# Will this change to a Trainium2 kernel pass its check?

The kernel runs 3 model parts in a row (stable3, qwenmoe, mobilellm) on the 8 cores of one Trainium2 chip. It is written with Tile and Bass and kept as a source tree under src/, which a build step joins into one file. The check builds it, runs it in the instruction-level simulator with the race detector on, and compares the outputs with a reference. The source before the change passes.

## The change

~~~diff
--- a/src/schedule.py
+++ b/src/schedule.py
@@ -35,7 +35,7 @@
     yield from m_plan.value_loads()
     yield from m_plan.out_loads()
     yield from m_plan.mlp_loads()
-HOLDS = {}
+HOLDS = {"q.gate10": "x1.slots", "m.vals": "x2"}
 def start_stream(cx):
     every = list(loads())
     for load in every:
~~~

## Review

The change fills the dictionary HOLDS in src/schedule.py, which was empty, with the entries q.gate10 to x1.slots and m.vals to x2. Where is HOLDS read in src, and where are the four names q.gate10, x1.slots, m.vals and x2 set?

~~~text
$ grep -rnE 'HOLDS|q\.gate|x1\.slots|m\.vals|"x2"|\.slots|"vals|gate10' src
src/qwenmoe/norm.py:9:    cx.q_gates = a.sb("q.gates")
src/qwenmoe/norm.py:13:    bank = a.ps("q.gatesB")
src/qwenmoe/norm.py:16:    cx.q_gatesB, cx.q_pick = a.sb("q.gatesB"), a.sb("q.pick")
src/qwenmoe/output.py:7:    cx.x2_slots = cx.exchange.send("x2", cx.x2_part[:])
src/qwenmoe/output.py:15:    cx.y1_slots = cx.exchange.send("y1.slots", cx.q_part[:].rearrange("p j t -> p (j t)"))
src/qwenmoe/plan.py:6:    Buf("q.gates", (ROUTED,), BF, "setup", "prepare", T),
src/qwenmoe/plan.py:8:    Buf("q.gatesB", (ROUTED, T), F32, "prepare", "q.factors"),
src/qwenmoe/plan.py:9:    Buf("q.xg", (J, T), BF, "q.norm", "q.gateup3"),
src/qwenmoe/plan.py:11:    Buf("q.r", (EXPERTS, T), F32, "q.factors", "q.gateup3"),
src/qwenmoe/plan.py:12:    Buf("q.tmp0", (3, T), F32, "q.gateup0", "q.gateup3"),
src/qwenmoe/plan.py:13:    Buf("q.tmp1", (3, T), F32, "q.gateup0", "q.gateup3"),
src/qwenmoe/plan.py:16:    Buf("x2.part", (CORES, A * 12), BF, "q.down", "x2"),
src/qwenmoe/plan.py:22:    Route("x2", "scatter", (CORES, A * 12), alone=True),
src/qwenmoe/plan.py:23:    Route("y1.slots", "scatter rows", (J * T,)),
src/qwenmoe/plan.py:27:    Bank("q.gatesB", 6, (ROUTED, T)),
src/stable3/output.py:6:    slots = cx.exchange.send("x1.slots", cx.s_part[:].rearrange("p j t -> p (j t)"))
src/stable3/plan.py:20:ROUTES = [Route("x1.slots", "scatter rows", ((A + B) * T,)), Route("x1", "gather rows", ((A + B) * T,))]
src/mobilellm/output.py:12:    cx.y2_slots = cx.exchange.send("y2.slots", part)
src/mobilellm/plan.py:40:    Route("x3.slots", "gather", (CORES, J * 12), alone=True),
src/mobilellm/plan.py:41:    Route("y2.slots", "scatter", (CORES, J * 6), alone=True),
src/mobilellm/plan.py:81:    yield Load("m.vals", (GROUPS, SLOTS * E), pieces(128, GROUPS, 3, _cache("v")))
src/mobilellm/attend.py:33:    bank, vals = a.ps("m.mix"), cx.stream["m.vals"]
src/mobilellm/attend.py:43:    cx.stream.retire("m.vals")
src/mobilellm/oproj.py:15:    cx.x3_slots = cx.exchange.send("x3.slots", cx.x3_part[:])
src/schedule.py:38:HOLDS = {}
src/schedule.py:42:        load.hold = HOLDS.get(load.name)
src/schedule.py:58:    ("q.gateup0", partial(q_gateup.matmuls, name="up", e=0), partial(q_gateup.unit, e=0)),
src/schedule.py:59:    ("q.gateup1", partial(q_gateup.expert, e=1)),
src/schedule.py:60:    ("q.gateup2", partial(q_gateup.expert, e=2)),
src/schedule.py:62:    ("q.gateup3", partial(q_gateup.expert, e=3), tables.log_exp),
src/schedule.py:64:    ("x2", q_output.share),
~~~

HOLDS is set at line 38 of src/schedule.py and read at line 42, and no other line matched it; x1.slots is sent at line 6 of src/stable3/output.py, m.vals is loaded at line 81 of src/mobilellm/plan.py, and "x2" is a step at line 64. No line of src spelled out q.gate10. What order do loads and steps have in src/schedule.py?

~~~text
$ cat -n src/schedule.py | sed -n '1,80p'
1	from contextlib import ExitStack
2	from functools import partial
3	from src.common import consts, tables
4	from src.common.arena import Arena
5	from src.common.exchange import Exchange
6	from src.common.stream import Stream
7	from src.common.warm import warm
8	from src.mobilellm import attend as m_attend
9	from src.mobilellm import mlp as m_mlp
10	from src.mobilellm import oproj as m_oproj
11	from src.mobilellm import output as m_output
12	from src.mobilellm import plan as m_plan
13	from src.mobilellm import prepare as m_prepare
14	from src.mobilellm import qkv as m_qkv
15	from src.qwenmoe import down as q_down
16	from src.qwenmoe import gateup as q_gateup
17	from src.qwenmoe import norm as q_norm
18	from src.qwenmoe import output as q_output
19	from src.qwenmoe import plan as q_plan
20	from src.stable3 import down as s_down
21	from src.stable3 import gateup as s_gateup
22	from src.stable3 import norm as s_norm
23	from src.stable3 import output as s_output
24	from src.stable3 import plan as s_plan
25	class Context:
26	    def __init__(self, tc, ins, outs):
27	        self.tc, self.nc, self.ins, self.outs = tc, tc.nc, ins, outs
28	def loads():
29	    yield from s_plan.gate_up_loads()
30	    yield from s_plan.down_loads()
31	    yield from q_plan.gate_up_loads()
32	    yield from q_plan.down_loads()
33	    yield from m_plan.key_loads()
34	    yield from m_plan.qkv_loads()
35	    yield from m_plan.value_loads()
36	    yield from m_plan.out_loads()
37	    yield from m_plan.mlp_loads()
38	HOLDS = {}
39	def start_stream(cx):
40	    every = list(loads())
41	    for load in every:
42	        load.hold = HOLDS.get(load.name)
43	    cx.stream = Stream(cx, every)
44	def open_exchange(cx):
45	    cx.exchange = Exchange(cx, cx.stack, ROUTES)
46	ROUTES = [*s_plan.ROUTES, *q_plan.ROUTES, *m_plan.ROUTES]
47	BUFFERS = [*consts.BUFFERS, *s_plan.BUFFERS, *q_plan.BUFFERS, *m_plan.BUFFERS, *(r.buffer() for r in ROUTES)]
48	BANKS = [*consts.BANKS, *s_plan.BANKS, *q_plan.BANKS, *m_plan.BANKS]
49	SCHEDULE = (
50	    ("setup", tables.log_exp, open_exchange, s_norm.load, q_norm.load, consts.setup, start_stream, partial(warm, count=80)),
51	    ("s.norm", s_norm.norm, tables.silu, consts.identify, s_norm.residual, m_prepare.load),
52	    ("s.gateup", s_gateup.gateup),
53	    ("prepare", q_norm.prepare, m_prepare.gains, m_prepare.rope_matrix, m_prepare.picks, tables.log_exp),
54	    ("s.down", s_down.down),
55	    ("x1", s_output.share),
56	    ("q.norm", q_norm.norm, q_gateup.start, partial(q_gateup.matmuls, name="gate", e=0)),
57	    ("q.factors", q_norm.factors, tables.silu),
58	    ("q.gateup0", partial(q_gateup.matmuls, name="up", e=0), partial(q_gateup.unit, e=0)),
59	    ("q.gateup1", partial(q_gateup.expert, e=1)),
60	    ("q.gateup2", partial(q_gateup.expert, e=2)),
61	    ("s.out", s_output.rows),
62	    ("q.gateup3", partial(q_gateup.expert, e=3), tables.log_exp),
63	    ("q.down", q_down.down),
64	    ("x2", q_output.share),
65	    ("q.keep", q_down.keep, q_output.send_rest),
66	    ("m.keys", m_prepare.keys),
67	    ("x2.take", q_output.take),
68	    ("m.qkv", m_qkv.tokens, m_qkv.project),
69	    ("m.rotate", m_qkv.rotate),
70	    ("m.scores", m_attend.scores),
71	    ("m.newvals", m_qkv.new_values),
72	    ("m.softmax", m_attend.softmax_rows),
73	    ("m.weights", m_attend.weights),
74	    ("m.values", m_attend.values),
75	    ("m.oproj", m_oproj.oproj),
76	    ("x3", m_oproj.share),
77	    ("y1.sum", q_output.sum_rest),
78	    ("x3.take", m_oproj.take),
79	    ("m.mlp", m_mlp.norm, tables.silu, m_output.own, m_mlp.gateup, m_mlp.down),
80	    ("m.out", m_output.share),
~~~

The same first result left open who reads the hold attribute that line 42 of src/schedule.py stores on a load. Which lines of src use hold, the stream class, retire, or the load class?

~~~text
$ grep -rnE 'hold|class |retire\(|\.issue|start_stream|\.stream\b' src
src/qwenmoe/down.py:7:    w = cx.stream[f"q.down{e}{c}"][:rows]
src/qwenmoe/down.py:23:            cx.stream.retire(f"q.down{e}{c}")
src/qwenmoe/gateup.py:11:        w = cx.stream[f"q.{name}{e}{j // HALF}"]
src/qwenmoe/gateup.py:16:    cx.stream.retire(f"q.{name}{e}0", f"q.{name}{e}1")
src/qwenmoe/plan.py:3:from src.common.stream import Load, pieces
src/stable3/down.py:8:    w = cx.stream[f"s.down{c}"][:rows]
src/stable3/down.py:19:        cx.stream.retire(f"s.down{c}")
src/stable3/gateup.py:9:            w = cx.stream[f"s.{name}{k0}"]
src/stable3/gateup.py:15:            cx.stream.retire(f"s.{name}{k0}")
src/stable3/plan.py:3:from src.common.stream import Load, pieces
src/mobilellm/mlp.py:15:            w = cx.stream[f"m.{name}"][:, j, 128 * m : 128 * (m + 1)]
src/mobilellm/mlp.py:17:    cx.stream.retire(f"m.{name}")
src/mobilellm/mlp.py:29:            w = cx.stream["m.down"][:, m, 128 * j : 128 * (j + 1)]
src/mobilellm/mlp.py:31:    cx.stream.retire("m.down")
src/mobilellm/plan.py:3:from src.common.stream import Load, pieces
src/mobilellm/prepare.py:46:    cx.m_kT, raw = a.sb("m.kT"), cx.stream["m.keys"]
src/mobilellm/prepare.py:57:    cx.stream.retire("m.keys")
src/mobilellm/attend.py:33:    bank, vals = a.ps("m.mix"), cx.stream["m.vals"]
src/mobilellm/attend.py:43:    cx.stream.retire("m.vals")
src/mobilellm/qkv.py:13:    return cx.stream[f"m.{name}"][:, j, lo:hi]
src/mobilellm/qkv.py:23:    cx.stream.retire("m.q", "m.k", "m.v")
src/mobilellm/oproj.py:5:    bank, w = a.ps("m.o"), cx.stream["m.wo"]
src/mobilellm/oproj.py:10:    cx.stream.retire("m.wo")
src/schedule.py:6:from src.common.stream import Stream
src/schedule.py:25:class Context:
src/schedule.py:39:def start_stream(cx):
src/schedule.py:42:        load.hold = HOLDS.get(load.name)
src/schedule.py:43:    cx.stream = Stream(cx, every)
src/schedule.py:50:    ("setup", tables.log_exp, open_exchange, s_norm.load, q_norm.load, consts.setup, start_stream, partial(warm, count=80)),
src/common/base.py:12:class Buf:
src/common/base.py:21:class Bank:
src/common/arena.py:19:class Arena:
src/common/stream.py:5:class Load:
src/common/stream.py:7:        self.name, self.shape, self.pieces, self.hold = name, tuple(shape), list(pieces), None
src/common/stream.py:18:class Stream:
src/common/stream.py:29:            if load.hold and load.hold not in self.cx.exchange.arrivals:
src/common/stream.py:36:            self.tiles[load.name] = self.issue(load, start)
src/common/stream.py:44:        if load.hold:
src/common/stream.py:45:            after(cx, section, cx.exchange.arrivals[load.hold], "the exchange has the DMA engines to itself")
src/common/stream.py:50:    def retire(self, *names):
(45 lines in all)
~~~

Lines 29 and 44 to 45 of src/common/stream.py read hold against cx.exchange.arrivals, and the loads run gate and up, down, keys, qkv, values, out and mlp by lines 28 to 37 of src/schedule.py. How does Stream place, issue, hold and retire loads, and does a held load stop those behind it?

~~~text
$ cat -n src/common/stream.py | sed -n '1,75p'
1	from src.common.arena import RING
2	from src.common.base import BF
3	from src.common.order import after
4	IN_FLIGHT = 5
5	class Load:
6	    def __init__(self, name, shape, pieces):
7	        self.name, self.shape, self.pieces, self.hold = name, tuple(shape), list(pieces), None
8	    @property
9	    def bytes(self):
10	        n = 2
11	        for d in self.shape:
12	            n *= d
13	        return -(-n // 32) * 32
14	def pieces(rows, total, step, source):
15	    for i in range(0, total, step):
16	        cut = slice(i, min(i + step, total))
17	        yield 0, rows, lambda t, cut=cut: t[:, cut], lambda ins, cut=cut: source(ins)[:, cut]
18	class Stream:
19	    def __init__(self, cx, loads):
20	        self.cx, self.loads, self.tiles = cx, loads, {}
21	        self.sems = [cx.tc.alloc_semaphore(f"stream{i}") for i in range(IN_FLIGHT)]
22	        self.next, self.live, self.head = 0, [], 0
23	        self.advance()
24	    def fits(self, start, size):
25	        return all(start + size <= a or b <= start for a, b, _ in self.live)
26	    def advance(self):
27	        while self.next < len(self.loads):
28	            load = self.loads[self.next]
29	            if load.hold and load.hold not in self.cx.exchange.arrivals:
30	                return
31	            start = self.head if self.head + load.bytes <= RING else 0
32	            if not self.fits(start, load.bytes):
33	                return
34	            self.live.append((start, start + load.bytes, load.name))
35	            self.head = start + load.bytes
36	            self.tiles[load.name] = self.issue(load, start)
37	            self.next += 1
38	    def issue(self, load, start):
39	        cx, sem = self.cx, self.sems[self.next % IN_FLIGHT]
40	        tile = cx.arena.ring(load.name, load.shape, BF, start)
41	        with cx.tc.tile_critical(done={(sem, 16 * len(load.pieces)): [tile]}, name=f"load {load.name}") as section:
42	            for lo, hi, view, source in load.pieces:
43	                cx.nc.sync.dma_start(out=view(tile[lo:hi]), in_=source(cx.ins)).then_inc(sem, 16)
44	        if load.hold:
45	            after(cx, section, cx.exchange.arrivals[load.hold], "the exchange has the DMA engines to itself")
46	        return tile
47	    def __getitem__(self, name):
48	        assert name in self.tiles, f"{name} is not loaded yet; live: {[n for _, _, n in self.live]}"
49	        return self.tiles[name]
50	    def retire(self, *names):
51	        for name in names:
52	            del self.tiles[name]
53	        self.live = [x for x in self.live if x[2] not in names]
54	        self.advance()
~~~

The looks so far showed x1.slots and x2 as routes sent through cx.exchange, but not when arrivals gains an entry. What does Exchange do in send, which key enters arrivals, and which semaphore and count does that entry hold?

~~~text
$ cat -n src/common/exchange.py | sed -n '1,80p'
1	from src.common.base import BF, CORES, GROUPS, Buf
2	ROWS = 16
3	WORDS = {
4	    "scatter": dict(rearrange="R p S f -> S p R f"),
5	    "gather": dict(repeat="R p f -> S p R f"),
6	    "scatter rows": dict(rearrange="R (S p) f -> S (R p) f"),
7	    "gather rows": dict(repeat="R p f -> S (R p) f"),
8	}
9	class Route:
10	    def __init__(self, name, kind, shape, alone=False):
11	        self.name, self.kind, self.shape, self.alone = name, kind, shape, alone
12	    def buffer(self):
13	        return Buf(self.name, self.shape, BF, "setup", "end")
14	class Exchange:
15	    def __init__(self, cx, stack, routes):
16	        self.cx, self.routes = cx, {r.name: (i, r) for i, r in enumerate(routes)}
17	        self.dests, self.arrivals = {r.name: cx.arena.sb(r.name) for r in routes}, {}
18	        self.handle = stack.enter_context(
19	            cx.tc.collective(replica_groups=GROUPS, shared_outs=[d[:] for d in self.dests.values()], sems=len(routes))
20	        )
21	    def send(self, name, source):
22	        i, route = self.routes[name]
23	        dest, sem = self.dests[name], self.handle.sems[i]
24	        n = self.handle.remote_dma_broadcast_einops(dest[:], source, remote_sem=sem, **WORDS[route.kind])
25	        self.arrivals[name] = self.handle.wait_inc(sem, n, acquire=[dest[:]], block_collective=route.alone)
26	        self.cx.stream.advance()
27	        return dest
28	def fold(cx, bank, slots, last=True):
29	    for r in range(CORES):
30	        cx.nc.tensor.matmul(bank, cx.eye[:], slots[:, r], start=r == 0, stop=last and r == CORES - 1, skip_group_check=not last)
31	def fold_rows(cx, bank, slots, first=True):
32	    cx.nc.tensor.matmul(bank, cx.rows_of[:], slots, start=first, stop=True, skip_group_check=not first)
~~~

Lines 26 to 37 of src/common/stream.py place loads strictly in order, so a held load stops those behind it, and lines 22 to 25 of src/common/exchange.py record arrivals before line 26 advances. What does after hold, by all the text of src/common/order.py?

~~~text
$ grep -rnE . src/common/order.py
1:from concourse import mybir
2:def after(cx, later, earlier, why):
3:    info = mybir.DependencyInfo(mybir.DependencyClass.Sync, mybir.DependencyReason.DATA)
4:    cx.tc.add_manual_dep(later, earlier.ins.name, info, reason=why)
~~~

Line 40 of src/common/stream.py takes its tile from cx.arena.ring at a start offset chosen at issue, and the hold changes which loads are live at that moment. What does the arena do in ring, how long is RING, and what orders a new tile after the readers of the old bytes?

~~~text
$ cat -n src/common/arena.py | sed -n '1,75p'
1	from src.common.base import P
2	RING = 146 * 1024
3	TOTAL = 206 * 1024
4	BANK = 2048
5	def pack(buffers, stages):
6	    at = {s: i for i, s in enumerate(stages)}
7	    life = {b.name: (at[b.born], at[b.dies]) for b in buffers}
8	    placed, where = [], {}
9	    for b in sorted(buffers, key=lambda b: (life[b.name][0] - life[b.name][1], -b.bytes, b.name)):
10	        lo, hi = life[b.name]
11	        start = 0
12	        for off, size, first, last in sorted(placed):
13	            if first <= hi and lo <= last and off < start + b.bytes and start < off + size:
14	                start = off + size
15	        placed.append((start, b.bytes, lo, hi))
16	        where[b.name] = start
17	        assert RING + start + b.bytes <= TOTAL, f"SBUF plan: {b.name} ends at {RING + start + b.bytes}"
18	    return where
19	class Arena:
20	    def __init__(self, tc, stack, buffers, banks, stages):
21	        self.sbuf = stack.enter_context(tc.sbuf_pool(name="arena", bufs=1))
22	        self.psum = stack.enter_context(tc.psum_pool(name="banks", bufs=1))
23	        self.buffers = {b.name: b for b in buffers}
24	        self.banks = {b.name: b for b in banks}
25	        assert len(self.buffers) == len(buffers) and len(self.banks) == len(banks)
26	        self.where = pack(buffers, stages)
27	        self.made = 0
28	    def tag(self, name):
29	        self.made += 1
30	        return f"{name}_{self.made}".replace(".", "_")
31	    def sb(self, name):
32	        b = self.buffers[name]
33	        return self.sbuf.tile([b.parts, *b.shape], b.dtype, offset=RING + self.where[name], name=self.tag(name))
34	    def ring(self, name, shape, dtype, offset, parts=P):
35	        return self.sbuf.tile([parts, *shape], dtype, offset=offset, name=self.tag(name))
36	    def ps(self, name):
37	        b = self.banks[name]
38	        return self.psum.tile([b.parts, *b.shape], b.dtype, offset=b.bank * BANK, name=self.tag(name))
~~~

The sync queue issues the loads by line 43 of src/common/stream.py, and a wait for x1.slots or x2 would stand on it. Which other lines of src place work on nc.sync or start DMA, and which lines send routes?

~~~text
$ grep -rnE 'nc\.sync|dma_start|exchange\.send|Load\(|^(RING|J|A|B|T|E|HALF|EXPERTS|SLOTS|GROUPS|ROUTED|CORES)\b.*=|_loads|wait_inc|^[A-Z_, ]+ = ' src
src/qwenmoe/down.py:4:PLACES = [("q.y0", 0, 5), ("q.y1", 5, 4), ("q.y2", 9, 4), ("q.y3", 13, 3)]
src/qwenmoe/norm.py:8:    nc.scalar.dma_start(out=cx.q_g[:], in_=cx.ins["qwenmoe_g_m"].rearrange("(p j) -> p j", j=J))
src/qwenmoe/norm.py:10:    nc.scalar.dma_start(out=cx.q_gates[:], in_=cx.ins["qwenmoe_gates"][:, :])
src/qwenmoe/config.py:1:T, D, EPS = 96, 2048, 1e-06
src/qwenmoe/config.py:2:J = D // 128
src/qwenmoe/config.py:3:ROUTED, F = 3, 704 // 2
src/qwenmoe/config.py:4:EXPERTS = ROUTED + 1
src/qwenmoe/config.py:5:ROWS = [128, 128, 96]
src/qwenmoe/config.py:6:STARTS = [0, 128, 256]
src/qwenmoe/config.py:7:NEXT_T, NEXT = 48, 1152
src/qwenmoe/config.py:8:A = NEXT // 128
src/qwenmoe/config.py:9:B = J - A
src/qwenmoe/config.py:10:ALL, PAIR = ("core_a", "core_b", "hbm"), ("core_a", "core_b")
src/qwenmoe/config.py:11:SPEC = {
src/qwenmoe/output.py:7:    cx.x2_slots = cx.exchange.send("x2", cx.x2_part[:])
src/qwenmoe/output.py:15:    cx.y1_slots = cx.exchange.send("y1.slots", cx.q_part[:].rearrange("p j t -> p (j t)"))
src/qwenmoe/output.py:22:    cx.y1 = cx.exchange.send("y1", mine[:])[:].rearrange("p (j t) -> p j t", t=T)
src/qwenmoe/output.py:29:    cx.nc.sync.dma_start(out=cx.outs[1][:, :], in_=y[:])
src/qwenmoe/plan.py:5:BUFFERS = [
src/qwenmoe/plan.py:21:ROUTES = [
src/qwenmoe/plan.py:26:BANKS = [
src/qwenmoe/plan.py:39:HALF = J // 2
src/qwenmoe/plan.py:40:def gate_up_loads():
src/qwenmoe/plan.py:47:                yield Load(f"q.{name}{e}{half}", (HALF, F), pieces(128, HALF, HALF // 2, source))
src/qwenmoe/plan.py:48:def down_loads():
src/qwenmoe/plan.py:54:            yield Load(f"q.down{e}{c}", (D,), pieces(rows, D, D, source))
src/stable3/norm.py:9:        nc.sync.dma_start(out=cx.s_x[:, part], in_=cx.ins["stable3_x"][:, part])
src/stable3/norm.py:12:        nc.scalar.dma_start(out=cx.s_gb[:, i], in_=cx.ins[name].rearrange("(p k) -> p k", k=K))
src/stable3/config.py:1:T, D, EPS = 96, 2560, 1e-06
src/stable3/config.py:2:K = D // 128
src/stable3/config.py:3:F = 6912 // 8
src/stable3/config.py:4:FULL, REST = divmod(F, 128)
src/stable3/config.py:5:CHUNKS = FULL + 1
src/stable3/config.py:6:ROWS = [128] * FULL + [REST]
src/stable3/config.py:7:NEXT = 2048
src/stable3/config.py:8:A, B = NEXT // 128, (D - NEXT) // 128
src/stable3/config.py:9:STEP = 4
src/stable3/config.py:10:ALL = ("core_a", "core_b", "hbm")
src/stable3/config.py:11:SPEC = {
src/stable3/output.py:6:    slots = cx.exchange.send("x1.slots", cx.s_part[:].rearrange("p j t -> p (j t)"))
(126 lines in all)
~~~

Offsets follow load order alone by line 31 of src/common/stream.py; after adds a Sync dependency from load section to wait; the 126-line list was cut before its end, so sync users behind line 6 of src/stable3/output.py stayed unseen. Where do the libraries define add_manual_dep, tile_critical, wait_inc and block_collective?

~~~text
$ grep -rnE 'def (add_manual_dep|tile_critical|wait_inc|remote_dma_broadcast_einops|collective|__enter__|__exit__|_wait_inc.*)\b|block_collective|manual_dep' lib/concourse
(library or docs, not printed)
~~~

The libraries grep pointed to lib/concourse/tile_rust.pyi lines 675 and 849 for add_manual_dep and tile_critical, and to lib/concourse/tile.py lines 607 to 679 for wait and block_collective. Does tile_critical with done let a later load on the same stream semaphore start before the earlier count is reached, and what does it wait for?

~~~text
$ cat -n lib/concourse/tile_rust.pyi | sed -n '840,919p'
(library or docs, not printed)
~~~

Lines 849 to 855 of lib/concourse/tile_rust.pyi give the signature of tile_critical and do not say what done waits for, so the reuse of a stream semaphore stays open, and tile.py was not read. What do the docs say of done, block_collective, wait_inc and add_manual_dep?

~~~text
$ grep -rnE 'done=|`done`|block_collective|wait_inc|add_manual_dep' docs
(library or docs, not printed)
~~~

Line 147 of docs/trainium-docs/programming-models/02-tile.md says done values count from entry and sections can share a semaphore, but its matches did not show how sections overlap. The first libraries grep pointed to lib/concourse/open_sends.py lines 656 and 694. Which orders of sends, waits and other work does it refuse?

~~~text
$ cat -n lib/concourse/open_sends.py | sed -n '636,702p'
(library or docs, not printed)
~~~

The lines read in lib/concourse/open_sends.py do not mention loads on the sync queue. Open remain the step order inside a done section, the wait_inc result that after uses, and sync users in the unseen part of the list. Does the changed kernel pass?

## Verdict

1. The change makes q.gate10 wait for x1.slots and m.vals for x2. Before, HOLDS was empty, so ring space alone delayed placing a load.
2. Load missing: advance stops at a held load (src/common/stream.py 29 to 30), and so do the loads behind it. send records the arrival and then advances (src/common/exchange.py 25 to 26). Steps x1 and x2 (src/schedule.py 55 and 64) precede q.gateup1 (59) and m.values (74), and the m loads behind m.vals likely serve later steps. Closed for the two held loads.
3. Shared ring bytes: line 31 takes the offset from load order and head, line 32 still checks live loads, and line 39 takes the semaphore from the same index. Offsets and indices are unchanged. Closed for placement; the wait on the old tile's readers is Tile's and likely unchanged.
4. Semaphore reuse: the Tile page says values count from a section's entry and sections can share a semaphore. How overlapping sections are kept apart was not read; open, likely safe.
5. Deadlock weighs most: line 45 adds a Sync dependency of the load on the arrival, so sync may block. The send is traced before the load, and q.down loads precede m.vals in load order. Other sync users were not all seen, nor the engine of wait_inc; open, likely no cycle.
6. Refusal: the result of wait_inc was not read for a route without alone; open, likely accepted.
7. The delay likely costs only time.

Forecast: passes.

## The check

~~~text
tile_stack_stable3_qwenmoe_mobilellm.py: 37 modules, 1102 lines
Relative error of output 0 in the simulator: 3.004e-03
Relative error of output 1 in the simulator: 4.558e-03
Relative error of output 2 in the simulator: 5.935e-03
1 passed
~~~

## What the pass rests on

The changed kernel passed, so the hazards left open in the trace did not fire in this run, though the result does not show why. Lines 29 to 30 of src/common/stream.py stop the loads behind a held one. In src/qwenmoe/gateup.py, which lookup needs q.gate10, and which lines retire what stands ahead of it?

~~~text
$ cat -n src/qwenmoe/gateup.py | sed -n '1,45p'
1	from src.common import glu
2	from src.common.matmul import accumulate
3	from src.qwenmoe.config import J, ROUTED, ROWS, STARTS
4	from src.qwenmoe.plan import HALF
5	def start(cx):
6	    cx.q_hid, cx.q_turn, cx.q_gu = cx.arena.sb("q.hid"), 0, {}
7	def matmuls(cx, name, e):
8	    bank = cx.q_gu[name] = cx.arena.ps(f"q.gu{cx.q_turn % 3}")
9	    cx.q_turn += 1
10	    for j in range(J):
11	        w = cx.stream[f"q.{name}{e}{j // HALF}"]
12	        accumulate(cx, [
13	            (bank[:rows, c], w[:, j % HALF, STARTS[c] : STARTS[c] + rows], cx.q_xg[:, j], j == 0 and c == 0, j == J - 1)
14	            for c, rows in enumerate(ROWS)
15	        ])
16	    cx.stream.retire(f"q.{name}{e}0", f"q.{name}{e}1")
17	def unit(cx, e):
18	    tmp = cx.arena.sb(f"q.tmp{e % 2}")
19	    spans = ((slice(0, 2), ROWS[0]), (slice(2, 3), ROWS[2]))
20	    for span, rows in spans:
21	        glu.gate(cx, tmp[:rows, span], cx.q_gu["gate"][:rows, span], cx.q_r[:rows, ROUTED])
22	    for span, rows in spans:
23	        glu.up(cx, cx.q_hid[:rows, e, span], tmp[:rows, span], cx.q_gu["up"][:rows, span], cx.q_r[:rows, e])
24	def expert(cx, e):
25	    matmuls(cx, "gate", e)
26	    matmuls(cx, "up", e)
27	    unit(cx, e)
~~~

The same result also left open the order of the qwenmoe loads, since only lines 40, 47, 48 and 54 of the load functions in src/qwenmoe/plan.py had been matched. Which loads stand ahead of q.gate10 and which behind it, and does the first expert lie wholly ahead?

~~~text
$ cat -n src/qwenmoe/plan.py | sed -n '1,60p'
1	from src.common.base import BF, CORES, F32, Bank, Buf
2	from src.common.exchange import Route
3	from src.common.stream import Load, pieces
4	from src.qwenmoe.config import A, D, EXPERTS, F, J, ROUTED, ROWS, STARTS, T
5	BUFFERS = [
6	    Buf("q.gates", (ROUTED,), BF, "setup", "prepare", T),
7	    Buf("q.g", (J,), BF, "setup", "q.norm"),
8	    Buf("q.gatesB", (ROUTED, T), F32, "prepare", "q.factors"),
9	    Buf("q.xg", (J, T), BF, "q.norm", "q.gateup3"),
10	    Buf("q.sq", (J, T), BF, "q.norm", "q.factors"),
11	    Buf("q.r", (EXPERTS, T), F32, "q.factors", "q.gateup3"),
12	    Buf("q.tmp0", (3, T), F32, "q.gateup0", "q.gateup3"),
13	    Buf("q.tmp1", (3, T), F32, "q.gateup0", "q.gateup3"),
14	    Buf("q.hid", (EXPERTS, 3, T), BF, "q.norm", "q.down"),
15	    Buf("q.pick", (12,), BF, "prepare", "x2.take", T),
16	    Buf("x2.part", (CORES, A * 12), BF, "q.down", "x2"),
17	    Buf("q.part", (J, T), BF, "q.keep", "y1.sum"),
18	    Buf("y1.mine", (J * T,), BF, "y1.sum", "y1.rows", 16),
19	    Buf("q.y", (D,), BF, "y1.rows", "end", T),
20	]
21	ROUTES = [
22	    Route("x2", "scatter", (CORES, A * 12), alone=True),
23	    Route("y1.slots", "scatter rows", (J * T,)),
24	    Route("y1", "gather rows", (J * T,)),
25	]
26	BANKS = [
27	    Bank("q.gatesB", 6, (ROUTED, T)),
28	    Bank("q.stats", 3, (T,)),
29	    *[Bank(f"q.gu{b}", b, (3, T)) for b in range(3)],
30	    Bank("q.y0", 4, (5, T)),
31	    Bank("q.y1", 5, (4, T)),
32	    Bank("q.y2", 6, (4, T)),
33	    Bank("q.y3", 7, (3, T)),
34	    Bank("x2.sum", 0, (A, 12)),
35	    *[Bank(f"y1.sum{i}", b, (512,), F32, 16) for i, b in enumerate((6, 7, 0))],
36	    Bank("q.out6", 6, (8, 128), BF, T),
37	    Bank("q.out7", 7, (8, 128), BF, T),
38	]
39	HALF = J // 2
40	def gate_up_loads():
41	    for e in range(EXPERTS):
42	        for name in ("gate", "up"):
43	            for half in range(2):
44	                def source(ins, name=name, e=e, half=half):
45	                    w = ins[f"qwenmoe_w_{name}"][e] if e < ROUTED else ins[f"qwenmoe_w_s{name[0]}"][:, :]
46	                    return w.rearrange("(p j) f -> p j f", j=J)[:, HALF * half : HALF * (half + 1)]
47	                yield Load(f"q.{name}{e}{half}", (HALF, F), pieces(128, HALF, HALF // 2, source))
48	def down_loads():
49	    for e in range(EXPERTS):
50	        for c, rows in enumerate(ROWS):
51	            def source(ins, e=e, c=c, rows=rows):
52	                w = ins["qwenmoe_w_down"][e] if e < ROUTED else ins["qwenmoe_w_sd"][:, :]
53	                return w[STARTS[c] : STARTS[c] + rows, :]
54	            yield Load(f"q.down{e}{c}", (D,), pieces(rows, D, D, source))
~~~

The pass likewise did not show which loads stand behind m.vals, although step x2 precedes m.keys in src/schedule.py. What do lines 60 to 105 of src/mobilellm/plan.py list as the sizes and the order of the mobilellm loads?

~~~text
$ cat -n src/mobilellm/plan.py | sed -n '50,105p'
50	    Bank("m.v", 5, (KV * E,), BF, 12),
51	    Bank("m.newk", 1, (36,)),
52	    Bank("m.rope", 3, (ROWS,)),
53	    Bank("m.vrows", 5, (E,), F32, ROWS),
54	    Bank("m.scores", 4, (S + 2,), F32, ROWS),
55	    Bank("m.pT3", 3, (SLOTS // 2, ROWS), BF),
56	    Bank("m.pT1", 1, (SLOTS // 2, ROWS), BF),
57	    Bank("m.mix", 0, (ROWS,)),
58	    Bank("m.o", 5, (J, 12)),
59	    Bank("m.stats3", 3, (T,)),
60	    Bank("m.gate", 1, (M, T)),
61	    Bank("m.up", 2, (M, T)),
62	    Bank("m.down", 4, (J, T)),
63	    Bank("y2.sum", 5, (J * 6,)),
64	    Bank("m.out0", 0, (8, 128), BF, T),
65	    Bank("m.out3", 3, (8, 128), BF, T),
66	]
67	def _rows(name):
68	    return lambda ins: ins[f"mobilellm_{name}"][:, :].rearrange("(j p) f -> p j f", p=128)
69	def _cache(name):
70	    def source(ins):
71	        flat = ins[f"mobilellm_{name}_past"][:, :, :, :].rearrange("b k s e -> (b k s e)")
72	        return flat.rearrange("(g q f) -> q g f", q=128, f=SLOTS * E)
73	    return source
74	def key_loads():
75	    yield Load("m.keys", (GROUPS, SLOTS * E), pieces(128, GROUPS, 3, _cache("k")))
76	def qkv_loads():
77	    yield Load("m.q", (J, Q), pieces(128, J, 3, _rows("w_q")))
78	    yield Load("m.k", (J, KV * E), pieces(128, J, 9, _rows("w_k")))
79	    yield Load("m.v", (J, KV * E), pieces(128, J, 9, _rows("w_v")))
80	def value_loads():
81	    yield Load("m.vals", (GROUPS, SLOTS * E), pieces(128, GROUPS, 3, _cache("v")))
82	def out_loads():
83	    yield Load("m.wo", (5, D), [
84	        *pieces(128, 4, 2, lambda ins: ins["mobilellm_w_o"][0:512, :].rearrange("(c p) d -> p c d", p=128)),
85	        (0, 64, lambda t: t[:, 4], lambda ins: ins["mobilellm_w_o"][512:576, :]),
86	    ])
87	def mlp_loads():
88	    yield Load("m.gate", (J, HID), pieces(128, J, 3, _rows("w_gate")))
89	    yield Load("m.up", (J, HID), pieces(128, J, 3, _rows("w_up")))
90	    yield Load("m.down", (M, D), pieces(128, M, 1, lambda ins: ins["mobilellm_w_down"][:, :].rearrange("(c p) d -> p c d", p=128)))
~~~

Lines 80 to 90 of src/mobilellm/plan.py, called in the order of lines 35 to 37 of src/schedule.py, put m.wo, m.gate, m.up and m.down behind m.vals; lines 40 to 47 of src/qwenmoe/plan.py put the first expert's four loads ahead of q.gate10, which line 11 of src/qwenmoe/gateup.py looks up with e=1. Does releasing q.gate10 only at step x2, line 64 of src/schedule.py, stop the build at step q.gateup1?

The safety rests on the choice of x1.slots, whose arrival is recorded before q.gateup1 looks up q.gate10. Line 29 of src/common/stream.py stops at a held load until its route is in arrivals. With x2 as the route, the record comes at step x2, line 64 of src/schedule.py, after q.gateup1 at line 59. The loads of expert 0 are issued, then advance returns at q.gate10, and line 48 of src/common/stream.py should fail its assertion while the kernel is traced.

~~~diff
--- a/src/schedule.py
+++ b/src/schedule.py
@@ -35,7 +35,7 @@
     yield from m_plan.value_loads()
     yield from m_plan.out_loads()
     yield from m_plan.mlp_loads()
-HOLDS = {"q.gate10": "x1.slots", "m.vals": "x2"}
+HOLDS = {"q.gate10": "x2", "m.vals": "x2"}
 def start_stream(cx):
     every = list(loads())
     for load in every:
~~~

The build should stop in step q.gateup1 with the AssertionError of line 48, saying that q.gate10 is not loaded yet, likely with an empty live list; the simulator should not start.

~~~text
tile_stack_stable3_qwenmoe_mobilellm.py: 37 modules, 1102 lines
src/main.py:8: in tile_stack_stable3_qwenmoe_mobilellm_kernel
src/schedule.py:93: in schedule__run
src/qwenmoe/gateup.py:25: in qwenmoe_gateup__expert
src/qwenmoe/gateup.py:11: in qwenmoe_gateup__matmuls
src/common/stream.py:48: in __getitem__
E   AssertionError: q.gate10 is not loaded yet; live: []
1 failed
~~~

## Why

In src/schedule.py, the changed HOLDS ties q.gate10 to x1.slots and m.vals to x2. In src/common/stream.py, advance returns at a held load until its route is in arrivals; in src/common/exchange.py, send records the arrival and then calls advance. Step x1 precedes q.gateup1, which looks up q.gate10, and step x2 precedes m.values. The changed kernel passed. With only the route of q.gate10 changed to x2, sent after q.gateup1, the build stopped at line 48 of src/common/stream.py: q.gate10 was not loaded. These two runs isolate the route of q.gate10, but not the hold on m.vals, the Sync dependency at line 45 or the shared stream semaphores. The kernel passed here with q.gate10 unheld or held until a route sent before its first lookup, and failed with it held until one sent after.

Read before the verdict: src/schedule.py:1-80, src/common/stream.py:1-75, src/common/exchange.py:1-80, src/common/arena.py:1-75, lib/concourse/tile_rust.pyi:840-919, lib/concourse/open_sends.py:636-702.
